# Will this change to a Trainium2 kernel pass its check?

The kernel runs 3 model parts in a row (vith, stable3, phimoe) on the 8 cores of one Trainium2 chip. It is written with Tile and Bass and kept as a source tree under src/, which a build step joins into one file. The check builds it, runs it in the instruction-level simulator with the race detector on, and compares the outputs with a reference. The source before the change passes.

## The change

~~~diff
--- a/src/vith/norm2.py
+++ b/src/vith/norm2.py
@@ -58,17 +58,19 @@
         (range(4, 8), k.dve, s.d_free, s.d_full, d, k.pd[d % 2]),
         (range(8, 10), k.dve, s.d_free, s.d_full, d + 1, k.pd[(d + 1) % 2]),
     ):
-        ps = blocks(slot, len(js), 256)
         pe.wait_ge(free, max(n - 1, 0))
-        for i in range(2):
-            op = flip(k, ps[:, :, i * 128 : i * 128 + 128], T.h2r[:, i], slice(0, 128), js, 10)
+        for x, j in enumerate(js):
+            for i in range(2):
+                lo = x % 2 * 256 + i * 128
+                op = pe.matmul(slot[:, x // 2, lo : lo + 128], T.h2r[:, i, j::10], T.eye[:], start=True, stop=True)
         op.then_inc(full, 1)
         eng.wait_ge(full, n + 1)
         for x, j in enumerate(js):
+            ps = slot[:, x // 2, x % 2 * 256 : x % 2 * 256 + 256]
             if eng is k.act:
-                op = eng.activation(out[:, j], ps[:, x], FN.Identity, scale=col(k, "g_m", j), bias=col(k, "b_m", j))
+                op = eng.activation(out[:, j], ps, FN.Identity, scale=col(k, "g_m", j), bias=col(k, "b_m", j))
             else:
-                op = eng.tensor_scalar(out[:, j], ps[:, x], col(k, "g_m", j), col(k, "b_m", j), OP.mult, OP.add)
+                op = eng.tensor_scalar(out[:, j], ps, col(k, "g_m", j), col(k, "b_m", j), OP.mult, OP.add)
         op.then_inc(free, 1)
     return a + 1, d + 2
 
--- a/src/vith/order.py
+++ b/src/vith/order.py
@@ -135,11 +135,15 @@
     a, d = norm2.columns(k, 6, a, d)
     norm2.send(k, a, d)
     norm2.add_bias(k, 6)
-    warm.keep_d(k, d, k.t.raw3[:, 0, 0].rearrange("p j c -> p (j c)")[:, :512], 12)
+    some = k.t.raw3[:, 0, 0].rearrange("p j c -> p (j c)")[:, :512]
+    warm.keep_d(k, d, some, 12)
     warm.table(k, FN.Gelu_apprx_tanh)
     for j in range(4, 6):
         weights.combine(k, j)
-    return norm2.first_columns(k, a, d)
+    a, d = norm2.first_columns(k, a, d)
+    for _ in range(3):
+        k.pe.matmul(k.pa[a % 2][:, 0, :], k.t.eye[:], some, start=True, stop=True)
+    return a, d
 def fold(k, g, d):
     d = finish.fold_group(k, g, d)
     finish.give_credit(k, g, d)
~~~

## Review

The change rewrites PSUM addressing in norm2.py and adds three matmuls at the end of a function in order.py. What do the whole surroundings of the first changed hunk in src/vith/norm2.py look like, including the semaphores s.d_free and s.d_full?

~~~text
$ cat -n src/vith/norm2.py | sed -n '1,80p'
1	from src.common import norm
2	from src.common.consts import col
3	from src.common.exchange import GAIN, push
4	from src.common.flip import blocks, flip
5	from src.common.stream import N
6	from src.common.types import FN, OP
7	from src.vith.config import GROUPS
8	ROWS = slice(0, 96)
9	def part(k, n, cols, after_d):
10	    k.dve.wait_ge(k.s.d_free, after_d)
11	    return norm.part(k, n, k.t.x1[:], ROWS, 1280, range(cols.start // 320, cols.stop // 320))
12	def rows(k, n, last):
13	    norm.root(k, n, ROWS, last)
14	    norm.center(k, n, k.t.x1[:], ROWS, k.t.h2[:])
15	def add_bias(k, n):
16	    s, T, pool = k.s, k.t, k.pool
17	    pool.wait_ge(s.ld[N["b_down"] % 16], 16 * (N["b_down"] // 16 + 1))
18	    pool.wait_ge(s.n_xn, n + 1)
19	    pool.tensor_tensor(T.x1[:], T.x1[:], T.b_down[:], OP.add).then_inc(s.xo, 1)
20	def columns(k, n, a, d):
21	    s, T, pe = k.s, k.t, k.pe
22	    pe.wait_ge(s.n_xn, n + 1)
23	    halves = blocks(k.pa[a % 2], 4, 96), blocks(k.pd[d % 2], 6, 96)
24	    pe.wait_ge(s.a_free, max(a - 1, 0))
25	    flip(k, halves[0], T.h2[:], ROWS, range(4), 10).then_inc(s.a_full, 1)
26	    pe.wait_ge(s.d_free, max(d - 1, 0))
27	    flip(k, halves[1], T.h2[:], ROWS, range(4, 10), 10).then_inc(s.d_full, 1)
28	    k.act.wait_ge(s.colf, 2)
29	    k.act.wait_ge(s.a_full, a + 1)
30	    k.dve.wait_ge(s.d_full, d + 1)
31	    for j in range(10):
32	        ps = (halves[0][:, j] if j < 4 else halves[1][:, j - 4]).rearrange("p (u i q) -> p u i q", u=3, i=2)
33	        if j < 4:
34	            op = k.act.activation(T.h2T[:, :, j], ps, FN.Identity, scale=col(k, "g_m", j), bias=col(k, "b_m", j))
35	        else:
36	            op = k.dve.tensor_scalar(T.h2T[:, :, j], ps, col(k, "g_m", j), col(k, "b_m", j), OP.mult, OP.add)
37	        if j in (3, 9):
38	            op.then_inc((s.a_free, s.d_free)[j == 9], 1)
39	    return a + 1, d + 1
40	def send_first(k, n):
41	    u = GROUPS[0]
42	    k.pool.wait_ge(k.s.n_xn, n + 1)
43	    push(k, k.t.h2r[:], k.t.h2[32 * u : 32 * u + 32, :], k.s.r_h20, k.s.t_h2, repeat="R (i p) n -> S (R p) i n", sizes={"i": 2})
44	def send(k, after_a, after_d):
45	    s, T = k.s, k.t
46	    k.pool.wait_ge(s.a_free, after_a)
47	    k.pool.wait_ge(s.d_free, after_d)
48	    for u, recv in zip(GROUPS[1:], (s.r_h21, s.r_h22)):
49	        push(k, T.all2[:, u], T.h2T[:, u], recv, s.t_h2, repeat="R p j i q -> S p R j i q")
50	def first_group(k):
51	    return k.t.all2[:, GROUPS[0]].rearrange("p r j i q -> p (r j i q)").rearrange("p (j n) -> p j n", j=10)
52	def first_columns(k, a, d):
53	    s, T, pe = k.s, k.t, k.pe
54	    pe.wait_ge(s.r_h20, GAIN)
55	    out = first_group(k)
56	    for js, eng, free, full, n, slot in (
57	        (range(4), k.act, s.a_free, s.a_full, a, k.pa[a % 2]),
58	        (range(4, 8), k.dve, s.d_free, s.d_full, d, k.pd[d % 2]),
59	        (range(8, 10), k.dve, s.d_free, s.d_full, d + 1, k.pd[(d + 1) % 2]),
60	    ):
61	        ps = blocks(slot, len(js), 256)
62	        pe.wait_ge(free, max(n - 1, 0))
63	        for i in range(2):
64	            op = flip(k, ps[:, :, i * 128 : i * 128 + 128], T.h2r[:, i], slice(0, 128), js, 10)
65	        op.then_inc(full, 1)
66	        eng.wait_ge(full, n + 1)
67	        for x, j in enumerate(js):
68	            if eng is k.act:
69	                op = eng.activation(out[:, j], ps[:, x], FN.Identity, scale=col(k, "g_m", j), bias=col(k, "b_m", j))
70	            else:
71	                op = eng.tensor_scalar(out[:, j], ps[:, x], col(k, "g_m", j), col(k, "b_m", j), OP.mult, OP.add)
72	        op.then_inc(free, 1)
73	    return a + 1, d + 2
~~~

The change adds three matmuls after norm2.first_columns in src/vith/order.py. What stands before and after that point in the order of the kernel?

~~~text
$ cat -n src/vith/order.py | sed -n '85,164p'
85	    cols, held = a, None
86	    def value_rows(t, a):
87	        return qkv.project(k, "v", t, a, 0, lambda k, a: (k.pa[a % 2], max(a - 1, cols)))
88	    for i in range(2):
89	        d = attend.row_max(k, 0, i, d, cols)
90	    a = value_rows(1, a)
91	    d = scored = attend.row_max(k, 0, 2, d, cols)
92	    for i in range(2, 4):
93	        a = value_rows(i, a)
94	    for n in range(4):
95	        if n < 3:
96	            d = attend.row_max(k, n + 1, 0, d, cols)
97	        d = lifted = attend.lift_part(k, n, d, scored)
98	        if n < 3:
99	            d = attend.row_max(k, n + 1, 1, d, cols)
100	        else:
101	            warm.keep_d(k, d, k.t.qkT[:, 0, :512], 2)
102	        a = attend.weights(k, n, 0, a, lifted)
103	        if n:
104	            d = attend.values(k, n - 1, d, held)
105	            if n == 2:
106	                out_proj.send_mix(k, 0, d)
107	        else:
108	            a = value_rows(4, a)
109	        if n < 3:
110	            d = scored = attend.row_max(k, n + 1, 2, d, cols)
111	        for j in range(1, 3):
112	            a = attend.weights(k, n, j, a, lifted)
113	            if n == 0 and j == 1:
114	                a = value_rows(5, a)
115	        held = a
116	    warm.keep_d(k, d, k.t.qkT[:, 0, :512], 5)
117	    d = attend.values(k, 3, d, held)
118	    return a, d
119	def owner(k, a, d):
120	    out_proj.send_mix(k, 1, d)
121	    warm.keep_d(k, d, k.t.qkT[:, 0, :512], 8)
122	    weights.combine(k, 0)
123	    a, d = out_proj.flip_mix(k, a, d)
124	    warm.keep_d(k, d, k.t.qkT[:, 0, :512], 2)
125	    after = a, d
126	    for j in range(1, 4):
127	        weights.combine(k, j)
128	    for cols in (slice(0, 640), slice(640, 960), slice(960, 1280)):
129	        d = out_proj.project(k, cols, d, *after)
130	        last = norm2.part(k, 6, cols, d)
131	    phimoe_load.first(k, d)
132	    norm2.rows(k, 6, last)
133	    norm2.send_first(k, 6)
134	    a = weights.bias(k, a)
135	    a, d = norm2.columns(k, 6, a, d)
136	    norm2.send(k, a, d)
137	    norm2.add_bias(k, 6)
138	    warm.keep_d(k, d, k.t.raw3[:, 0, 0].rearrange("p j c -> p (j c)")[:, :512], 12)
139	    warm.table(k, FN.Gelu_apprx_tanh)
140	    for j in range(4, 6):
141	        weights.combine(k, j)
142	    return norm2.first_columns(k, a, d)
143	def fold(k, g, d):
144	    d = finish.fold_group(k, g, d)
145	    finish.give_credit(k, g, d)
146	    return d
147	def mlp_groups(k, a, d):
148	    for f in range(HID):
149	        a = mlp.up(k, 0, GROUPS[0], f, a, d)
150	    weights.combine(k, 6)
151	    phimoe_load.middle(k, a)
152	    held = a
153	    for i in range(2):
154	        a, d = mlp.down(k, 0, i, a, d, held)
155	        mlp.send(k, 0, i, a, d)
156	    for f in range(HID):
157	        a = mlp.up(k, 1, GROUPS[1], f, a, d)
158	        if f % 2 == 0:
159	            weights.combine(k, 7 + f // 2)
160	    held = a
161	    sends = []
162	    for i in range(2):
163	        a, d = mlp.down(k, 1, i, a, d, held, None if i else lambda d: fold(k, 0, d))
164	        if i == 0:
~~~

The change writes k.pa[a % 2] without a wait and reads k.t.raw3. Where in src are pa, a_free, a_full and raw3 used?

~~~text
$ grep -rnE 'k\.pa\b|\.pa =|\.pd =|a_free|a_full|raw3|def flip|def blocks' src
src/stable3/plan.py:8:    "raw3": (101376, (128, 3, 2, 10, 320), BF, 0, 3),
src/stable3/finish.py:4:    s, T, pe, act, rows, slot = k.s, k.t, k.pe, k.act, slice(32 + 32 * g, 64 + 32 * g), k.pa[a % 2]
src/stable3/finish.py:6:    pe.wait_ge(s.a_free, max(a - 1, 0))
src/stable3/finish.py:10:    op.then_inc(s.a_full, 1)
src/stable3/finish.py:11:    act.wait_ge(s.a_full, a + 1)
src/stable3/finish.py:15:    op.then_inc(s.a_free, 1)
src/stable3/finish.py:18:    k.pool.wait_ge(k.s.a_free, after_a)
src/stable3/finish.py:21:    k.pool.wait_ge(k.s.a_free, after_a)
src/stable3/finish.py:25:    k.pool.wait_ge(k.s.a_free, after_a)
src/stable3/weights.py:14:    act.activation(tmp, T.raw3[:, :, 0, j, :], FN.Copy, scale=col(k, "g_s", j)).then_inc(s.cb_a, 1)
src/stable3/weights.py:16:    dve.scalar_tensor_tensor(T.w3[:, j], T.raw3[:, :, 1, j, :], col(k, "g_s", 10 + j), tmp, OP.mult, OP.add).then_inc(s.cb_d, 1)
src/stable3/weights.py:23:    s, T, pe, act, slot = k.s, k.t, k.pe, k.act, k.pa[a % 2]
src/stable3/weights.py:27:    pe.wait_ge(s.a_free, max(a - 1, 0))
src/stable3/weights.py:31:            op = pe.matmul(slot[rows, b, :480], T.bcol[:, n, :], T.raw3[:, :, n // 10, n % 10, b * 160 : b * 160 + 160], start=n < 4, stop=n >= 16)
src/stable3/weights.py:32:    op.then_inc(s.a_full, 1)
src/stable3/weights.py:33:    act.wait_ge(s.a_full, a + 1)
src/stable3/weights.py:34:    act.copy(T.row3[:], slot[:, :, :480]).then_inc(s.a_free, 1)
src/stable3/out_proj.py:4:def flip_mix(k, i, a, after_d):
src/stable3/out_proj.py:6:    out = blocks(k.pa[a % 2], 3, 128)
src/stable3/out_proj.py:8:    pe.wait_ge(s.a_free, max(a - 1, 0))
src/stable3/out_proj.py:11:    op.then_inc(s.a_full, 1)
src/stable3/out_proj.py:12:    k.act.wait_ge(s.a_full, a + 1)
src/stable3/out_proj.py:13:    k.act.copy(T.mT3[:, i % 2], out).then_inc(s.a_free, 1)
src/stable3/out_proj.py:17:    eng, free, full, ps = ((k.act, s.a_free, s.a_full, k.pa), (k.dve, s.d_free, s.d_full, k.pd))[c % 2]
src/stable3/out_proj.py:20:        pe.wait_ge(s.a_free, after_a)
src/stable3/out_proj.py:43:    k.pool.wait_ge(s.a_free, after_a)
src/stable3/attend.py:12:    k.pe.wait_ge(k.s.a_free, after_a)
src/stable3/attend.py:23:    T, ps, n = k.t, k.pa[a % 2], (i + 1) * 128
src/stable3/attend.py:35:    pe.wait_ge(s.a_free, after_a)
src/stable3/load.py:14:            load(k, f"{n}{h}", t.raw3[:, i, h], I[f"stable3_w_{n}"][h * 1280 : h * 1280 + 1280, :].rearrange("(p j) n -> p j n", p=128))
src/stable3/load.py:16:    k.sp.wait_ge(k.s.a_full, after_a)
src/stable3/load.py:17:    k.dve.wait_ge(k.s.a_full, after_a)
src/stable3/qkv.py:21:    pool.wait_ge(k.s.a_full, after_a)
src/stable3/qkv.py:28:    slot, parts = k.pa[n % 2], {"qk": (0, 1), "v": (2,)}[part]
src/stable3/qkv.py:32:        pe.wait_ge(s.a_free, max(n - 1, 0))
src/stable3/qkv.py:41:    op.then_inc(s.a_full, 1)
src/stable3/qkv.py:43:    act.wait_ge(s.a_full, n + 1)
src/stable3/qkv.py:46:        act.copy(T.v3[:, t, :, :80], heads[:, 0]).then_inc(s.a_free, 1)
src/stable3/qkv.py:51:        act.copy(rest[:, :, :, 20:80], heads[:, :, :, 20:]).then_inc(s.a_free, 1)
src/stable3/qkv.py:58:    dve.wait_ge(s.a_free, after_a)
(123 lines in all)
~~~

The owner function calls columns, sends T.h2T with norm2.send and then calls warm.keep_d, weights.combine and first_columns, which waits a_free only for a-1 before writing its own slot. Open hazards: the three matmuls overwrite pa[a % 2] before ACT has read columns' bank; the rewritten reads of PSUM or of raw3. What does keep_d wait for and write?

~~~text
$ cat -n src/common/warm.py | sed -n '1,60p'
1	def start(k, count):
2	    k.pe.wait_ge(k.s.cst, 2)
3	    k.pe.wait_ge(k.s.cst_d, 1)
4	    for _ in range(count):
5	        k.pe.matmul(k.pd[1][:, 0, :128], k.t.eye[:], k.t.eye[:], start=True, stop=True)
6	def keep_d(k, d, data, count):
7	    k.pe.wait_ge(k.s.d_free, max(d - 1, 0))
8	    for _ in range(count):
9	        k.pe.matmul(k.pd[d % 2][:, 0, :], k.t.eye[:], data, start=True, stop=True)
10	def table(k, fn):
11	    k.act.wait_ge(k.s.cst_d, 1)
12	    k.act.activation(k.t.mv[:, 0, 7:8], k.t.eps[:, 0:1], fn)
~~~

keep_d waits only d_free and writes only pd, so it gives no a_free order. The PSUM views of columns come from blocks and are passed to flip. How do blocks and flip place block x, against slot[:, x // 2, x % 2 * 256] of the replacement matmul?

~~~text
$ cat -n src/common/flip.py | sed -n '1,50p'
1	from src.common.types import BF
2	def blocks(slot, n, width):
3	    return slot[:, 0, : n * width // 2].bitcast(BF).rearrange("p (n w) -> p n w", n=n)
4	def flip(k, out, src, rows, js, n):
5	    for i, j in enumerate(js):
6	        op = k.pe.transpose(out[:, i, :], src[rows, j::n], k.t.eye[rows, rows])
7	    return op
~~~

The order.py lines do not show the PSUM tiles. Where are k.pa, k.pd and eye placed and typed?

~~~text
$ grep -rnE '\bpa\b|\bpd\b|psum|PSUM|"eye"' src
src/stable3/finish.py:4:    s, T, pe, act, rows, slot = k.s, k.t, k.pe, k.act, slice(32 + 32 * g, 64 + 32 * g), k.pa[a % 2]
src/stable3/weights.py:23:    s, T, pe, act, slot = k.s, k.t, k.pe, k.act, k.pa[a % 2]
src/stable3/out_proj.py:6:    out = blocks(k.pa[a % 2], 3, 128)
src/stable3/out_proj.py:17:    eng, free, full, ps = ((k.act, s.a_free, s.a_full, k.pa), (k.dve, s.d_free, s.d_full, k.pd))[c % 2]
src/stable3/attend.py:11:    T, ps, n = k.t, k.pd[d % 2], (i + 1) * 128
src/stable3/attend.py:20:    T, flat = k.t, blocks(k.pd[d % 2], 4, 128)
src/stable3/attend.py:23:    T, ps, n = k.t, k.pa[a % 2], (i + 1) * 128
src/stable3/attend.py:34:    sums = k.pd[d % 2][:, 0, :324].rearrange("p (h e) -> p h e", e=81)
src/stable3/qkv.py:28:    slot, parts = k.pa[n % 2], {"qk": (0, 1), "v": (2,)}[part]
src/stable3/qkv.py:67:    out = blocks(k.pa[a % 2], 8, 128)
src/common/warm.py:5:        k.pe.matmul(k.pd[1][:, 0, :128], k.t.eye[:], k.t.eye[:], start=True, stop=True)
src/common/warm.py:9:        k.pe.matmul(k.pd[d % 2][:, 0, :], k.t.eye[:], data, start=True, stop=True)
src/common/arena.py:26:    k.pa, k.pd = ([nc.alloc_psum_tensor(f"{r}{i}", [128, 2, 512], mybir.dt.float32) for i in range(2)] for r in ("pa", "pd"))
src/common/arena.py:28:    return (k.pa[0], k.pd[0], k.pa[1], k.pd[1])[a % 4], max(a - 3, 0)
src/common/sections.py:16:    return [getattr(k.t, n)[:] for n in TILES[name]] + [p[:] for p in k.pa + k.pd]
src/common/consts.py:4:    "eye": (0, (128, 128), BF, 0, 8),
src/common/fold.py:11:    s, pe, dve, slot = k.s, k.pe, k.dve, k.pd[d % 2]
src/vith/norm2.py:23:    halves = blocks(k.pa[a % 2], 4, 96), blocks(k.pd[d % 2], 6, 96)
src/vith/norm2.py:57:        (range(4), k.act, s.a_free, s.a_full, a, k.pa[a % 2]),
src/vith/norm2.py:58:        (range(4, 8), k.dve, s.d_free, s.d_full, d, k.pd[d % 2]),
src/vith/norm2.py:59:        (range(8, 10), k.dve, s.d_free, s.d_full, d + 1, k.pd[(d + 1) % 2]),
src/vith/mlp.py:13:    ps = k.pa[a % 2][:, 0, :256]
src/vith/mlp.py:36:        eng, free, full, n, ring = ((k.act, s.a_free, s.a_full, a, k.pa), (k.dve, s.d_free, s.d_full, d, k.pd))[c]
src/vith/order.py:87:        return qkv.project(k, "v", t, a, 0, lambda k, a: (k.pa[a % 2], max(a - 1, cols)))
src/vith/finish.py:32:    out = blocks(k.pd[d % 2], 10, 32)
src/vith/out_proj.py:21:    halves = blocks(k.pa[a % 2], 5, 96), blocks(k.pd[d % 2], 5, 96)
src/vith/out_proj.py:33:    ps, n = k.pd[d % 2], (cols.stop - cols.start) // 320
src/vith/attend.py:7:    T, ps = k.t, k.pd[d % 2]
src/vith/attend.py:14:    T, out = k.t, blocks(k.pd[d % 2], 3, 128)
src/vith/attend.py:19:    T, ps = k.t, k.pa[a % 2]
src/vith/attend.py:27:    sums = k.pd[d % 2][:, 0, :243].rearrange("p (i e) -> p i e", e=81)
src/phimoe/experts.py:62:    return ((k.act, s.a_free, s.a_full, a, k.pa[a % 2]), (k.dve, s.d_free, s.d_full, d, k.pd[d % 2]))[q % 2]
src/phimoe/experts.py:78:    s, T, pe, act, slot = k.s, k.t, k.pe, k.act, k.pa[a % 2]
src/phimoe/experts.py:90:    multiply(k, unit_pieces(k, k.pd[d % 2], "up")).then_inc(s.d_full, 1)
src/phimoe/experts.py:93:    dve.tensor_tensor(T.hid_rows[:, :UNITS], T.sg[:], k.pd[d % 2][:, 0, :UNITS], OP.mult).then_inc(s.d_free, 1)
src/phimoe/experts.py:98:    flip_units(k, k.pd[d % 2]).then_inc(s.d_full, 1)
src/phimoe/experts.py:100:    flipped_units(k, k.dve.tensor_copy, k.pd[d % 2]).then_inc(s.d_free, 1)
src/phimoe/route.py:17:    ps = k.pd[d % 2][:, 0]
src/phimoe/route.py:48:    flip_back(k, k.pd[d % 2]).then_inc(s.d_full, 1)
src/phimoe/route.py:50:    dve.tensor_copy(T.back[:], flipped(k.pd[d % 2])).then_inc(s.d_free, 1)
(53 lines in all)
~~~

arena.py line 26 places pa and pd as two tensors each of 128 by 2 by 512 fp32. Does weights.combine or weights.bias put an order between ACT's read of the columns slot and PE?

~~~text
$ cat -n src/stable3/weights.py | sed -n '1,60p'
1	from src.common.consts import COLS, col
2	from src.common.stream import N
3	from src.common.types import FN, OP
4	def combine(k, j):
5	    s, T, act, dve = k.s, k.t, k.act, k.dve
6	    if j == 0:
7	        act.wait_ge(s.colf, 3)
8	        for n in ("q0", "k0", "v0"):
9	            act.wait_ge(s.ld[N[n] % 16], 16 * (N[n] // 16 + 1))
10	        for n in ("q1", "k1", "v1"):
11	            dve.wait_ge(s.ld[N[n] % 16], 16 * (N[n] // 16 + 1))
12	    act.wait_ge(s.cb_d, max(j - 1, 0))
13	    tmp = T.tmp3[:, j % 2].rearrange("p (s c) -> p s c", s=3)
14	    act.activation(tmp, T.raw3[:, :, 0, j, :], FN.Copy, scale=col(k, "g_s", j)).then_inc(s.cb_a, 1)
15	    dve.wait_ge(s.cb_a, j + 1)
16	    dve.scalar_tensor_tensor(T.w3[:, j], T.raw3[:, :, 1, j, :], col(k, "g_s", 10 + j), tmp, OP.mult, OP.add).then_inc(s.cb_d, 1)
17	def bias_columns(k):
18	    n = N["b_s"]
19	    k.dve.wait_ge(k.s.ld[n % 16], 16 * (n // 16 + 1))
20	    lo = COLS["b_s"][0]
21	    k.dve.tensor_copy(k.t.bcol[:, :, 0], k.t.cols[:, lo : lo + 20])
22	def bias(k, a):
23	    s, T, pe, act, slot = k.s, k.t, k.pe, k.act, k.pa[a % 2]
24	    pe.wait_ge(s.colf, 3)
25	    for n in ("q0", "q1", "k0", "k1", "v0", "v1"):
26	        pe.wait_ge(s.ld[N[n] % 16], 16 * (N[n] // 16 + 1))
27	    pe.wait_ge(s.a_free, max(a - 1, 0))
28	    for b in range(2):
29	        for n in range(20):
30	            rows = slice(32 * (n % 4), 32 * (n % 4) + 32)
31	            op = pe.matmul(slot[rows, b, :480], T.bcol[:, n, :], T.raw3[:, :, n // 10, n % 10, b * 160 : b * 160 + 160], start=n < 4, stop=n >= 16)
32	    op.then_inc(s.a_full, 1)
33	    act.wait_ge(s.a_full, a + 1)
34	    act.copy(T.row3[:], slot[:, :, :480]).then_inc(s.a_free, 1)
35	    return a + 1
~~~

combine orders DVE after ACT by cb_a and ACT after DVE by cb_d, and has no PE instruction. The PE order after first_columns decides what the three matmuls meet next. Who waits on which a_free and d_free counts in src/vith/mlp.py?

~~~text
$ cat -n src/vith/mlp.py | sed -n '1,60p'
1	from src.common.consts import col
2	from src.common.exchange import GAIN, SENT, scatter_tile
3	from src.common.stream import N
4	from src.common.types import FN
5	from src.vith.config import HID, KT
6	from src.vith.norm2 import first_group
7	def hidden(k, g):
8	    return (k.t.hid0, k.t.hid1)[g % 2]
9	def part(k, m):
10	    return ((k.t.part0[:], k.s.t_p0), (k.t.part1[:], k.s.t_p1), (k.t.part2[:], k.s.t_p2))[m % 3]
11	def up(k, g, u, f, a, d):
12	    s, T, pe = k.s, k.t, k.pe
13	    ps = k.pa[a % 2][:, 0, :256]
14	    if f == 0:
15	        if g:
16	            pe.wait_ge((s.r_h21, s.r_h22)[g - 1], GAIN)
17	        pe.wait_ge(s.ld[N["w_up"] % 16], 16 * (N["w_up"] // 16 + 1))
18	    pe.wait_ge(s.a_free, max(a - 1, 0))
19	    for j in range(KT):
20	        if g == f == 0 and j in (0, 4, 8):
21	            pe.wait_ge((s.a_free, s.d_free)[j > 0], (a, d - 1, d)[j // 4])
22	        tokens = T.all2[:, u, :, j].rearrange("p r i q -> p i r q") if g else first_group(k)[:, j]
23	        op = pe.matmul(ps, T.w_up[:, j, f::HID], tokens, start=j == 0, stop=j == KT - 1)
24	    op.then_inc(s.a_full, 1)
25	    k.act.wait_ge(s.a_full, a + 1)
26	    k.act.activation(hidden(k, g)[:, f, :], ps, FN.Gelu_apprx_tanh, bias=col(k, "b_up", f)).then_inc(s.a_free, 1)
27	    return a + 1
28	def down(k, g, i, a, d, after_a, between=None):
29	    s, T, pe = k.s, k.t, k.pe
30	    m = 2 * g + i
31	    room, sent = part(k, m)
32	    pe.wait_ge(s.ld[N["w_down"] % 16], 16 * (N["w_down"] // 16 + 1))
33	    for c in range(2):
34	        if c and between:
35	            d = between(d)
36	        eng, free, full, n, ring = ((k.act, s.a_free, s.a_full, a, k.pa), (k.dve, s.d_free, s.d_full, d, k.pd))[c]
37	        ps = ring[n % 2]
38	        pe.wait_ge(free, max(n - 1, 0))
39	        for h in range(2):
40	            lo = c * 640 + h * 320
41	            for f in range(HID):
42	                if c == h == 0:
43	                    pe.wait_ge(s.a_free, after_a - HID + 1 + f)
44	                op = pe.matmul(ps[:, h, :320], hidden(k, g)[:, f, i * 128 : i * 128 + 128], T.w_down[:, f, lo : lo + 320], start=f == 0, stop=f == HID - 1)
45	        op.then_inc(full, 1)
46	        eng.wait_ge(full, n + 1)
47	        if m >= 3:
48	            eng.wait_ge(sent, SENT * (m // 3))
49	        out = room[:, c * 640 : c * 640 + 640].rearrange("p (h n) -> p h n", h=2)
50	        (eng.copy if eng is k.act else eng.tensor_copy)(out, ps[:, :, :320]).then_inc(free, 1)
51	    return a + 1, d + 1
52	def send(k, g, i, after_a, after_d):
53	    s = k.s
54	    room, sent = part(k, 2 * g + i)
55	    if g == 2 and i == 0:
56	        k.pool.wait_ge(s.cr0, GAIN)
57	    k.pool.wait_ge(s.a_free, after_a)
58	    k.pool.wait_ge(s.d_free, after_d)
59	    scatter_tile(k, k.t.inbox[:, 1 - g % 2, i], room, (s.r_in0, s.r_in1)[g % 2], sent)
~~~

mlp.up at line 18 waits a_free for a - 1. Any load after the owner stage into the raw3 bytes that the three matmuls read matters. Which lines hold phimoe_load's functions and their waits?

~~~text
$ grep -rnE 'def |wait_ge|load\(' src/phimoe/load.py
8:def early(k):
12:    load(k, "gates", k.t.gates[:], gates[:, :, bass.ds(k.pid * 2, 2)])
13:    load(k, "gates_all", k.t.gates_all[:], gates)
14:def piece(k, n, x, i, window):
17:    load(k, f"{n}{x}{i}", experts.block(k, n, x, slice(m * i, m * i + m)), w, window=window)
18:def first(k, after_d):
19:    k.sp.wait_ge(k.s.d_full, after_d)
22:            k.sp.wait_ge(k.s.r_h22, GAIN)
24:def middle(k, after_a):
25:    k.sp.wait_ge(k.s.a_free, after_a)
26:    k.sp.wait_ge(k.s.cb_d, 10)
27:    k.sp.wait_ge(k.s.r_in0, 2 * GAIN)
33:def middle_b(k):
34:    k.sp.wait_ge(k.s.r_n1, GAIN)
38:def late_b(k, after_d):
41:        k.sp.wait_ge(sem, 2 * SENT)
42:    k.sp.wait_ge(k.s.d_full, after_d)
44:        load(k, f"dn1{j}", t.w_dn_b[:, j], w[1, j * 128 : j * 128 + 128, :], window=4)
45:def late(k, after_a):
47:    k.sp.wait_ge(k.s.a_full, after_a)
48:    k.sp.wait_ge(k.s.n_xn, 10)
52:            load(k, f"dn0{j}{h}", t.w_dn_a[:, j, cols], w[0, j * 128 : j * 128 + 128, cols], window=8)
54:        load(k, f"dn{x}3", t.w_dn_a[64 * x : 64 * x + 64, 3], w[x, 384:, :], window=8)
~~~

load.py lines 24 to 27 wait a_free after mlp.up, so raw3's next tenants follow the matmuls. send_first's push sends h2 rows and raises r_h20 on receivers. Does push in exchange.py carry any order from a sender's ACT or a core's a_free?

~~~text
$ cat -n src/common/exchange.py | sed -n '1,60p'
1	from src.common.types import ALL
2	GAIN = 16
3	PAIR_GAIN = 32
4	SENT = 16
5	def hello(k):
6	    k.pool.remote_sem_update_broadcast(k.s.hello, k.s.t_cr, bir_kernel_barrier=ALL)
7	def push(k, dst, src, recv, sent, **pattern):
8	    k.pool.remote_dma_broadcast_einops(dst, src, recv, sent, **pattern)
9	def scatter_tile(k, inbox, part, recv, sent):
10	    push(k, inbox, part, recv, sent, rearrange="R (S p) n -> S (R p) n")
11	def credit(k, sem):
12	    k.pool.remote_sem_update_broadcast(sem, k.s.t_cr)
~~~

push carries no ACT wait; r_h20 follows n_xn of senders. Which lines of src wait on or raise cb_a or cb_d, the only candidates seen between ACT and DVE after columns?

~~~text
$ grep -rnE 'cb_a|cb_d|pe\.wait_ge\(k?\.?s\.cb' src
src/stable3/weights.py:12:    act.wait_ge(s.cb_d, max(j - 1, 0))
src/stable3/weights.py:14:    act.activation(tmp, T.raw3[:, :, 0, j, :], FN.Copy, scale=col(k, "g_s", j)).then_inc(s.cb_a, 1)
src/stable3/weights.py:15:    dve.wait_ge(s.cb_a, j + 1)
src/stable3/weights.py:16:    dve.scalar_tensor_tensor(T.w3[:, j], T.raw3[:, :, 1, j, :], col(k, "g_s", 10 + j), tmp, OP.mult, OP.add).then_inc(s.cb_d, 1)
src/stable3/qkv.py:31:        pe.wait_ge(s.cb_d, 10)
src/common/sems.py:9:    "cb_a", "cb_d",
src/phimoe/load.py:26:    k.sp.wait_ge(k.s.cb_d, 10)
~~~

cb_a is waited for by DVE alone, and no line of PE in the owner stage waits cb_d. By the printed lines PE holds no wait for ACT's release of the columns slot when the three matmuls overwrite bank 0 of that slot.

## Verdict

1. The change turns the transposes of first_columns into matmuls against eye, over both banks of the slot for the groups of four blocks and in bank 0 for the group of two, and adds three PE matmuls into bank 0 of k.pa[a % 2] after it.
2. Matmuls: four 256-wide blocks fill two banks of 512 (arena.py 26); x // 2 and x % 2 * 256 match on writer and reader. Each group has start and stop. The free and full waits cover the whole slot. Closed.
3. raw3: weights.bias makes PE wait for its loads (weights.py 25-26). The next loads, in phimoe_load.middle, wait a_free after mlp.up. Likely closed.
4. pa: let columns use a. It returns a + 1, first_columns uses a + 1 and returns a + 2, so the new matmuls hit the slot of columns. ACT reads bank 0 there (norm2.py 34) and then raises a_free to a + 1. PE's last a_free wait, line 62, is for a. Before, the next writer of that slot was mlp.up, which waits for a + 1 (mlp.py 18).
5. Other paths: r_h20 comes from pushes that wait n_xn; the third group's d_free wait covers DVE's columns, which do not follow ACT's read; cb_a orders DVE, not PE, and DVE's later release is not waited for before the three matmuls. Nothing orders ACT's read before PE's write.
6. An unordered PSUM overwrite likely fires as a data race.

Forecast: data race.

## The check

~~~text
tile_stack_vith_stable3_phimoe.py: 45 modules, 1779 lines
E   concourse.bass_interp.WorkerRaceCondition: Worker process crashed during simulation: 3 (exit code 1), 6 (exit code 1)
E   Worker 3 raised bass_rust.PsumBankConflict: PSUM bank conflict (core 2): PE WRITE(pa0) and the earlier Activation READ(pa0) both use PSUM bank 0, partitions 0-31, and nothing orders them: the earlier instruction is Activation instruction #59 and engine PE is only synchronized with Activation instructions through #55. Two engines may not access one 2048-byte PSUM bank within the same 32-partition quadrant at the same time, reads included and whether or not their bytes overlap (here partitions 0-127 on Activation and 0-127 on PE): the bank is one single-ported RAM per partition and the hardware does not arbitrate. On trn2 the NEFF runs to completion and NRT reports TRAINIUM_NC_ERROR_TYPE_PSUM_COLLISION (NRT_EXEC_COMPLETED_WITH_ERR, code 1004), a colliding read can return corrupted data and a colliding Activation or DVE write is mostly dropped; measured for every pairing of a PE write, an Activation read or write and a DVE read or write in one block, clean across quadrants and across banks. Order the two with a semaphore wait, or put them on different banks. (neuron-cc's scheduler f
E   Prior Instruction I-1442 : ACT Activation out=[dt.bfloat16@timed_kernel/h2T_132_set+96:[[960, 128], [320, 3], [1, 32]]] in=[dt.bfloat16@pa0_set+288:[[2048, 128], [1, 96]], dt.float32@timed_kernel/colf_101_set+33:[[117, 128], [1, 1]], dt.float32@timed_kernel/colf_101_set+23:[[117, 128], [1, 1]], 0] func=ActivationFunctionType.Identity  update:S[a_free]++1 layer=timed_kernel
E   Current Instruction I-1516 :  PE Matmult out=[dt.float32@pa0_set:[[1024, 128], [1, 512]]] in=[dt.bfloat16@timed_kernel/raw3_150_set:[[19200, 128], [1, 512]], dt.bfloat16@timed_kernel/eye_94_set:[[128, 128], [1, 128]]] start_tensor_calc=True stop_tensor_calc=True tile_size=(128, 128) tile_position=(0, 0)  layer=timed_kernel
E   Prior READ AP: PhysicalAccessPattern(ap=[[2048, 128], [1, 96]], offset=288, dtype=dt.bfloat16, dynamic_ap_info=None, memref='pa0', memsetref='pa0_set', shape_register=None, bass_ap=None)
E   Current WRITE AP: PhysicalAccessPattern(ap=[[1024, 128], [1, 512]], offset=0, dtype=dt.float32, dynamic_ap_info=None, memref='pa0', memsetref='pa0_set', shape_register=None, bass_ap=None)
E   Prior Instruction Traceback:
E     File "test_sim_stack_vith_stable3_phimoe.py", line 1161, in test_tile_stack_vith_stable3_phimoe
E       _rtest()
E     File "test_sim_stack_vith_stable3_phimoe.py", line 867, in test_tile_stack_vith_stable3_phimoe
E       _ret = tile_stack_vith_stable3_phimoe_kernel(tc, ins, outs)
E     File "src/main.py:13, in tile_stack_vith_stable3_phimoe_kernel
E       schedule__run(common_kernel__open_kernel(tc, ins, outs))
E     File "src/schedule.py:27, in schedule__run
E       a, d = vith_order__owner(k, a, d)
E     File "src/vith/order.py:135, in vith_order__owner
E       a, d = vith_norm2__columns(k, 6, a, d)
E     File "src/vith/norm2.py:34, in vith_norm2__columns
E       op = k.act.activation(T.h2T[:, :, j], ps, common_types__FN.Identity, scale=common_consts__col(k, "g_m", j), bias=common_consts__col(k, "b_m", j))
E   Current Instruction Traceback:
E     File "test_sim_stack_vith_stable3_phimoe.py", line 1161, in test_tile_stack_vith_stable3_phimoe
E       _rtest()
E     File "test_sim_stack_vith_stable3_phimoe.py", line 867, in test_tile_stack_vith_stable3_phimoe
E       _ret = tile_stack_vith_stable3_phimoe_kernel(tc, ins, outs)
E     File "src/main.py:13, in tile_stack_vith_stable3_phimoe_kernel
E       schedule__run(common_kernel__open_kernel(tc, ins, outs))
E     File "src/schedule.py:27, in schedule__run
E       a, d = vith_order__owner(k, a, d)
E     File "src/vith/order.py:145, in vith_order__owner
E       k.pe.matmul(k.pa[a % 2][:, 0, :], k.t.eye[:], some, start=True, stop=True)
E   (The other workers' errors are in this exception's `raised`, and on stderr.)
1 failed
~~~

## Finding the cause

The check reported a PSUM bank conflict on pa0: PE's matmul at order.py line 145 against ACT's read at norm2.py line 34, with PE synchronized only through ACT instruction 55 where 59 is needed. Does a wait on a_free for a - 1 before the three matmuls remove it?

The message names PE's write to pa0 bank 0 at src/vith/order.py line 145 and the earlier ACT read of pa0 at src/vith/norm2.py line 34, which raises a_free. With a as passed to columns, columns fills pa[a % 2], first_columns takes a + 1 and returns a + 2, so the added matmuls write into pa[(a + 2) % 2], the slot of columns. The last a_free wait on PE before them, in first_columns, asks for (a + 1) - 1 = a, while ACT's release of the columns slot brings the count to a + 1. The first PE wait for a + 1 stands in mlp.up, line 18, after the added matmuls. The loop of three matmuls in order.py set it off, since it takes the slot without the wait that its ring needs.

~~~diff
--- a/src/vith/order.py
+++ b/src/vith/order.py
@@ -141,6 +141,7 @@
     for j in range(4, 6):
         weights.combine(k, j)
     a, d = norm2.first_columns(k, a, d)
+    k.pe.wait_ge(k.s.a_free, max(a - 1, 0))
     for _ in range(3):
         k.pe.matmul(k.pa[a % 2][:, 0, :], k.t.eye[:], some, start=True, stop=True)
     return a, d
~~~

The check likely passes: the wait asks for the count that ACT's release of the columns slot brings, which no later PE instruction has to precede, so the conflict on pa0 goes and no deadlock arises. The fp32 transposes by matmul likely give the same values as before.

~~~text
tile_stack_vith_stable3_phimoe.py: 45 modules, 1780 lines
Relative error of output 0 in the simulator: 3.503e-03
Relative error of output 1 in the simulator: 5.013e-03
Relative error of output 2 in the simulator: 6.032e-03
1 passed
~~~

## Why

The three matmuls added in src/vith/order.py write bank 0 of pa. With a as passed to columns, first_columns returns a + 2, so they land in the slot of columns, which ACT reads at src/vith/norm2.py line 34. PE's last a_free wait before them asks for a, while ACT's release of that slot brings a + 1. The first run reported PsumBankConflict on pa0, with PE synchronized only through Activation #55 and the read at #59. With one a_free wait for the returned a minus 1 added and nothing else changed, the check passed. In these runs PE's return to the columns slot held when a wait for ACT's release of it stood before the write, and failed when the first such wait came after it, in mlp.up.

Read before the verdict: src/vith/norm2.py:1-80, src/vith/order.py:85-164, src/common/warm.py:1-60, src/common/flip.py:1-50, src/stable3/weights.py:1-60, src/vith/mlp.py:1-60, src/common/exchange.py:1-60.
